# Will this change to a Trainium2 kernel pass its check?

The kernel runs 3 model parts in a row (persimmon, moonl, qwen317) on the 8 cores of one Trainium2 chip. It is written with Tile and Bass and kept as a source tree under src/, which a build step joins into one file. The check builds it, runs it in the instruction-level simulator with the race detector on, and compares the outputs with a reference. The source before the change passes.

## The change

~~~diff
--- a/src/common/consts.py
+++ b/src/common/consts.py
@@ -24,7 +24,7 @@
         return lambda: ctx.nc.vector.tensor_copy(self.vec[:, first : first + count], self.raw[:, first : first + count])
     def first(self, ctx):
         nc = ctx.nc
-        self.widen_first = self._load(ctx, FIRST, "scalar")
+        self.widen_first = self._load(ctx, FIRST, "gpsimd")
         nc.scalar.preload_act_table_set("natural_log_exp_and_others")
         nc.gpsimd.memset(self.ident[:], 1.0)
         nc.gpsimd.affine_select(self.ident[:], self.ident[:], pattern=[[-1, P]], compare_op=ALU.is_equal,
--- a/src/common/exchange.py
+++ b/src/common/exchange.py
@@ -26,24 +26,27 @@
 def scatter(ctx, stream, out, in_, pattern="R p S f -> S p R f", **sizes):
     with Exchange(ctx, [out], stream) as ex:
         return ex.scatter(out, in_, pattern, **sizes)
-def publish(ctx, n, mine, tiles, behind):
-    tc, nc = ctx.tc, ctx.nc
-    whole = nc.dram_tensor(f"whole_{n}", [tiles, CORES, OWN, mine.shape[-1]], BF)
-    flat = whole[:, :, :, :].rearrange("i r j f -> (i r j) f")
-    with tc.collective(replica_groups=GROUP, shared_outs=[flat], sems=1, stream=f"publish_{n}") as cc:
+def to_rank0(ctx, stream, slot, mine, whole, behind=None, then=lambda: None):
+    tc = ctx.tc
+    with tc.collective(replica_groups=GROUP, shared_outs=[whole], sems=1, stream=stream) as cc:
         (got,) = cc.sems
         for arm in tc.SwitchCoreId([mybir.EngineType.Pool], n=128):
             rank = arm.logical % CORES
-            own = whole[:, rank, :, :].rearrange("i j f -> (i j) f") if tiles == 1 else whole[:, rank, :, :]
             if rank:
                 peer = get_cc_xor_peer_info(arm.logical, rank)
-                send = cc.remote_dma(own, mine, remote_sem=got, pid=peer.peer_pid, routing_id=peer.peer_routing_id,
+                send = cc.remote_dma(slot(rank), mine, remote_sem=got, pid=peer.peer_pid, routing_id=peer.peer_routing_id,
                                      dma_engine_mask=peer.peer_dma_mask)
             else:
                 total = sum(bin(get_cc_xor_peer_info(arm.logical + r, r).peer_dma_mask).count("1") for r in range(1, CORES))
-                cc.wait_entry_barrier(synchronizes=[flat])
-                send = nc.gpsimd.dma_start(out=own, in_=mine)
-                cc.wait_inc(got, total, acquire=[flat])
-                nc.gpsimd.dma_start(out=ctx.outs[n][:, :], in_=flat)
-            order.after(ctx, send, behind, "the weights go first")
+                cc.wait_entry_barrier(synchronizes=[whole])
+                send = ctx.nc.gpsimd.dma_start(out=slot(0), in_=mine)
+                cc.wait_inc(got, total, acquire=[whole])
+                then()
+            if behind is not None:
+                order.after(ctx, send, behind, "others have the DMA engines")
+def publish(ctx, n, mine, tiles, behind):
+    whole = ctx.nc.dram_tensor(f"whole_{n}", [tiles, CORES, OWN, mine.shape[-1]], BF)
+    flat = whole[:, :, :, :].rearrange("i r j f -> (i r j) f")
+    to_rank0(ctx, f"publish_{n}", lambda rank: whole[:, rank, :, :], mine, flat, behind,
+             lambda: ctx.nc.gpsimd.dma_start(out=ctx.outs[n][:, :], in_=flat))
 
--- a/src/common/places.py
+++ b/src/common/places.py
@@ -5,7 +5,7 @@
 CONST = {
     "ident": _const(0, 256), "mask": _const(256, 256), "ones": _const(512, 256), "pick": _const(768, 32),
     "vec": _const(800, 480), "eps": (32 / 1024, 1280 / 1024, 1312 / 1024), "own16": _const(1344, 32), "own": _const(1376, 192),
-    "source": _const(9248, 256), "vec_rows": _const(1632, 256), "vec_raw": _const(1888, 256), "pick_i": _const(2848, 1152),
+    "source": _const(9248, 64), "vec_rows": _const(1632, 256), "vec_raw": _const(1888, 256), "pick_i": _const(2848, 1152),
     "stats": (160 / 1024, *((2144 + 160 * i) / 1024 for i in range(4))),
     "rows": _const(4000, 4096),
     "x_own": _const(8096, 4096),
@@ -38,14 +38,14 @@
     "m_qT": (2, A + 10), "m_rot": (1.5, A + 12), "m_t1": (3, A + 13.5), "m_t2": (3, W + 121.5), "m_rotT": (1, W + 124.5),
     "m_qL": (5.75, A + 32), "m_p": (1.25, A + 56, A + 57.25, A + 58.5), "m_pT": (2, A + 18, A + 20), "m_mixL": (5.75, A + 24),
     "m_mixT": (2, A + 30), "m_one": (1 / 32, *(A + 55 + i / 32 for i in range(16))), "m_sq": (1, A + 38),
-    "m_x3": (6, A + 32), "m_n3": (3, A + 39), "m_h3": (2, A + 42), "m_h3_all": (5, *(W + 88.5 + 5 * k for k in range(3))),
+    "m_x3": (6, A + 32), "m_n3": (3, A + 39), "m_h3": (2, A + 42), "m_h3_all": (15, W + 88.5),
     "m_hid": (5, A + 44), "m_th": (1.25, A + 10, A + 11.25), "m_gate": (1.25, A + 12.5, A + 13.75),
     "m_part": (3, A + 55, A + 58), "m_arrived": (3, A, A + 3, A + 6, A + 16, A + 19), "m_y1": (3, W + 116),
 }
 QWEN = {
     "k_past": (4, W + 106.5, W + 110.5, W + 84, A + 10), "v_past": (16, W),
     "kT": (8, W + 16, A + 24), "q_w_qkv": (16, W + 60), "q_w_o": (8, W + 76),
-    "q_sums": (1 / 32, A + 61), "q_sq": (1, A + 22.5), "q_n": (4, W + 119), "q_n_all": (4, W + 24), "q_x_all": (3, W + 28),
+    "q_sums": (1 / 32, A + 61), "q_sq": (1, A + 22.5), "q_n": (4, W + 119), "q_hT_own": (0.5, W + 123), "q_hT": (4, W + 24),
     "q_h": (4, W + 31), "q_part": (1, W + 35), "q_arrived": (8, W + 36), "q_y2": (1, W + 44), "q_one": (0.125, W + 45),
     "q_qk": (1, W + 45.125), "q_u": (1, W + 46.125), "q_t": (1, W + 47.125), "q_sq2": (1, W + 48.125), "q_qkv": (0.75, W + 49.125),
     "q_qm": (1, W + 50), "q_p": (1, W + 51), "q_pT": (1, W + 52), "q_dot": (0.5, W + 53), "q_fresh": (0.0625, W + 53.5),
--- a/src/moonl/attention.py
+++ b/src/moonl/attention.py
@@ -32,13 +32,14 @@
     plan.mixL = ctx.tile("m_mixL", [P, c.LT, 2, c.PAIRS, c.MY_TOKENS], BF)
     one_bank, two_banks = Banks(ctx, "m_s", [0, 1, 2, 3]), Banks(ctx, "m_s2", [0, 2])
     ps_t, ps_m, waiting, pTs = Banks(ctx, "m_pT", [4, 5]), Banks(ctx, "m_mix", [6, 7]), [], {}
-    def finish():
+    def turn_next():
         i, par, p = waiting.pop(0)
         if i not in pTs:
             pTs[i] = ctx.tile("m_pT", [P, c.TILES, 2, c.ROWS], BF)
         turn_p(ctx, i, par, p, pTs[i], ps_t)
         if par:
-            mix(ctx, plan, i, pTs[i], ps_m)
+            turned.append(i)
+    turned = []
     with ctx.tc.manual_schedule(engines={mybir.EngineType.PE}):
         for i in ORDER:
             n = 128 * (i + 1)
@@ -47,10 +48,18 @@
                 p, one = ctx.tile("m_p", [c.ROWS, c.TOKENS], BF), ctx.tile("m_one", [P, 8], F32)
                 softmax.rows(ctx, p[:, :n], s[:, :n], one[: c.ROWS, :], ctx.nc.vector)
                 waiting.append((i, par, p))
+                if turned:
+                    t = turned.pop(0)
+                    mix(ctx, plan, t, pTs[t], ps_m)
                 if len(waiting) > BEHIND:
-                    finish()
+                    turn_next()
         while waiting:
-            finish()
+            turn_next()
+            if turned and len(waiting) % 2:
+                t = turned.pop(0)
+                mix(ctx, plan, t, pTs[t], ps_m)
+        for t in turned:
+            mix(ctx, plan, t, pTs[t], ps_m)
 def lift(ctx, plan):
     nc, n = ctx.nc, c.MY_TOKENS
     plan.mixT, ring = ctx.tile("m_mixT", [P, c.HEADS, n], BF), Banks(ctx, "m_lift", [0, 2])
--- a/src/moonl/oproj.py
+++ b/src/moonl/oproj.py
@@ -3,7 +3,7 @@
 from src.common.exchange import Exchange
 from src.common.types import ACT, AX, BF, CORES, F32, P
 from src.moonl import config as c
-STEP = 4
+CHUNKS = (2, 4, 6)
 def project(ctx, plan):
     nc, n, one = ctx.nc, c.MY_TOKENS, ctx.tile("m_one", [P, 8], F32)
     ring = Banks(ctx, "m_x3", [4, 5, 6])
@@ -26,10 +26,11 @@
         nc.vector.tensor_scalar_mul(rows[:, 512 * k : 512 * k + 512], y[:], one[:n, 4:5])
     for k, y in enumerate(ys):
         nc.scalar.copy(plan.x3[:, 512 * k : 512 * k + 512], y[:])
-    own = ctx.tile("m_h3", [P, c.KT * n], BF)
-    turn.with_gain(ctx, Banks(ctx, "m_turn3", [0, 1]), rows, lambda k: own[:, k * n : k * n + n], "moonl_g_m", step=STEP)
-    plan.hg = [ctx.tile("m_h3_all", [P, CORES, STEP * n], BF) for _ in range(c.KT // STEP)]
-    with Exchange(ctx, [h[:] for h in plan.hg], "m_norm") as ex:
-        for k, h in enumerate(plan.hg):
-            plan.hg_arrived = ex.gather(h[:], own[:, k * STEP * n : (k + 1) * STEP * n])
+    own, whole = ctx.tile("m_h3", [P, c.KT * n], BF), ctx.tile("m_h3_all", [P, CORES * c.KT * n], BF)
+    turn.with_gain(ctx, Banks(ctx, "m_turn3", [0, 1]), rows, lambda k: own[:, k * n : k * n + n], "moonl_g_m", step=2)
+    cuts = [sum(CHUNKS[:k]) for k in range(len(CHUNKS) + 1)]
+    plan.hg = [(lo, hi, whole[:, CORES * n * lo : CORES * n * hi].rearrange("p (r f) -> p r f", r=CORES)) for lo, hi in zip(cuts, cuts[1:])]
+    with Exchange(ctx, [h for _, _, h in plan.hg], "m_norm") as ex:
+        for lo, hi, h in plan.hg:
+            plan.hg_arrived = ex.gather(h, own[:, lo * n : hi * n])
 
--- a/src/moonl/up.py
+++ b/src/moonl/up.py
@@ -1,7 +1,6 @@
 from src.common.arena import Banks
 from src.common.types import ACT, ALU, BF, CORES, F32, OWN, P
 from src.moonl import config as c
-from src.moonl.oproj import STEP
 def finish(ctx, plan, m, half, gate, up):
     nc, n = ctx.nc, c.MY_TOKENS
     th, g = ctx.tile("m_th", [P, 4, n], F32), ctx.tile("m_gate", [P, 4, n], F32)
@@ -19,12 +18,11 @@
         step = 1 if m == 0 else len(plan.hg)
         for first in range(0, len(plan.hg), step):
             for (half, part), y in ys.items():
-                for chunk in range(first, first + step):
-                    h4 = plan.hg[chunk][:].rearrange("p r (k t) -> p r k t", t=n)
-                    for k in range(STEP):
-                        kt = STEP * chunk + k
-                        nc.tensor.matmul(y[:], plan.w_gu[:, part, kt, 128 * m : 128 * m + 128], h4[:, 4 * half : 4 * half + 4, k, :],
-                                         start=kt == 0, stop=kt == c.KT - 1)
+                for lo, hi, h in plan.hg[first : first + step]:
+                    h4 = h.rearrange("p r (k t) -> p r k t", t=n)
+                    for k in range(lo, hi):
+                        nc.tensor.matmul(y[:], plan.w_gu[:, part, k, 128 * m : 128 * m + 128], h4[:, 4 * half : 4 * half + 4, k - lo, :],
+                                         start=k == 0, stop=k == c.KT - 1)
         for half in range(2):
             finish(ctx, plan, m, half, ys[half, 0], ys[half, 1])
 
--- a/src/persimmon/attention.py
+++ b/src/persimmon/attention.py
@@ -52,8 +52,8 @@
         normed[0] = ln1.rows(ctx, plan, 0)
         for half, on in enumerate(("act", "dve")):
             ln1.transpose(ctx, plan, 0, normed[0], half, early, on)
-        order.behind(ctx, ctx.const.widen_first(), plan.last_norm, "DVE takes the first tile ahead of the vectors")
         ln1.share_moments(ctx, plan)
+        order.behind(ctx, ctx.const.widen_first(), plan.own_moments, "DVE takes the moments ahead of the vectors")
         qkv.bias_rows(ctx, plan, Banks(ctx, "bias", [6, 7]))
         qkv.scale_weights(ctx, plan)
         for i in range(AHEAD):
@@ -90,9 +90,12 @@
                     normed[ahead + 1] = ln1.rows(ctx, plan, ahead + 1)
                 if len(turned_p) > (0 if project else 1):
                     mix_next()
+                if i >= c.TILES - 2 and h % 2:
+                    begin_next.pop(0)()
         while waiting or turned_p:
             if waiting:
                 turn_next()
             mix_next()
-        begin_next()
+        for begin in begin_next:
+            begin()
 
--- a/src/persimmon/heads.py
+++ b/src/persimmon/heads.py
@@ -5,25 +5,26 @@
 def load_tables(ctx, plan):
     plan.cs, plan.gains = ctx.tile("cs", [P, c.TILES, 2, c.ROT], BF), ctx.tile("gains", [P, 2, c.HEAD], BF)
     for n, name in enumerate(("cos", "sin")):
-        small(ctx, plan.cs[:, :, n, :], ctx.ins[f"persimmon_{name}"].rearrange("(i p) d -> p i d", p=P))
+        small(ctx, plan.cs[:, :, n, :], ctx.ins[f"persimmon_{name}"].rearrange("(i p) d -> p i d", p=P), "gpsimd")
     for n, name in enumerate(("g_qn", "g_kn")):
-        small(ctx, plan.gains[:, n, :], ctx.ins[f"persimmon_{name}"].unsqueeze(0).broadcast_to([P, c.HEAD]))
+        small(ctx, plan.gains[:, n, :], ctx.ins[f"persimmon_{name}"].unsqueeze(0).broadcast_to([P, c.HEAD]), "gpsimd")
 def tables(ctx, plan):
     nc, cs, gains = ctx.nc, plan.cs, plan.gains
     plan.table = ctx.tile("table", [P, c.TILES, 2, c.HEAD], F32)
     plan.swing = ctx.tile("swing", [P, c.TILES, 2, 2 * c.ROT], F32)
-    first = []
+    all_ops = []
     for n, factor in enumerate((c.SCALE, 1.0)):
         g = lambda a, b: gains[:, n, a:b].unsqueeze(1).broadcast_to([P, c.TILES, b - a])
         full, swing = plan.table[:, :, n, :], plan.swing[:, :, n, :]
         for half in range(2):
             lo, hi = 16 * half, 16 * half + 16
-            first.append(nc.vector.scalar_tensor_tensor(full[:, :, lo:hi], cs[:, :, 0, :], factor, g(lo, hi), ALU.mult, ALU.mult))
+            all_ops.append(nc.vector.scalar_tensor_tensor(full[:, :, lo:hi], cs[:, :, 0, :], factor, g(lo, hi), ALU.mult, ALU.mult))
             other = 16 - lo
-            nc.vector.scalar_tensor_tensor(swing[:, :, lo:hi], cs[:, :, 1, :], factor * (2 * half - 1), g(other, other + 16),
-                                           ALU.mult, ALU.mult)
-        nc.vector.tensor_scalar_mul(full[:, :, 32:], g(32, 64), factor)
-    order.behind(ctx, first[0], plan.last_norm, "DVE takes the norm ahead of the tables")
+            all_ops.append(nc.vector.scalar_tensor_tensor(swing[:, :, lo:hi], cs[:, :, 1, :], factor * (2 * half - 1),
+                                                          g(other, other + 16), ALU.mult, ALU.mult))
+        all_ops.append(nc.vector.tensor_scalar_mul(full[:, :, 32:], g(32, 64), factor))
+    for op in all_ops:
+        order.behind(ctx, op, plan.last_norm, "DVE takes the norm ahead of the tables")
 def norm_and_turn(ctx, plan, i, qk):
     nc = ctx.nc
     sq, qn, one = ctx.tile("sq", [P, 512], F32), ctx.tile("qn", [P, 512], F32), ctx.tile("stats", [P, 40], F32)
--- a/src/persimmon/ln1.py
+++ b/src/persimmon/ln1.py
@@ -5,11 +5,12 @@
     n, st = x.shape[0], ctx.tile("stats", [P, 40], F32)
     per, mv = st[:, 0:24].rearrange("p (a b) -> p a b", b=6), st[:n, 24:26]
     norms.moments(ctx, [x[:, 512 * k : 512 * k + 512] for k in range(4)], n, per, mv)
-    ctx.nc.vector.tensor_copy(out[:, 0:1], mv[:, 0:1])
+    last = ctx.nc.vector.tensor_copy(out[:, 0:1], mv[:, 0:1])
     norms.inverse_root(ctx, out[:, 1:2], mv[:, 1:2], c.EPS)
+    return last
 def share_moments(ctx, plan):
     own = ctx.tile("moments", [c.MY_TOKENS, 2], F32)
-    moments(ctx, plan.x, own)
+    plan.own_moments = moments(ctx, plan.x, own)
     plan.moments = ctx.tile("all_moments", [P, c.TILES, 2], F32)
     exchange.gather(ctx, "moments", plan.moments[:], own[:], "R (i j) f -> S (R j) i f", j=OWN)
 def rows(ctx, plan, i):
--- a/src/persimmon/loads.py
+++ b/src/persimmon/loads.py
@@ -7,10 +7,10 @@
         plan.xs[i] = ctx.tile("x", [P, c.WIDTH], BF)
         ctx.stream.load(plan.xs[i][:], ctx.ins["persimmon_x"][128 * i : 128 * i + 128, :])
 def own_rows(ctx, plan):
-    pid = ctx.nc.gpsimd.partition_id()
+    pid = ctx.nc.scalar.partition_id()
     plan.x = ctx.tile("x_own", [c.MY_TOKENS, c.WIDTH], BF)
     for i in range(c.TILES):
-        small(ctx, plan.x[OWN * i : OWN * i + OWN, :], ctx.ins["persimmon_x"][bass.ds(pid * OWN + 128 * i, OWN), :], "gpsimd")
+        small(ctx, plan.x[OWN * i : OWN * i + OWN, :], ctx.ins["persimmon_x"][bass.ds(pid * OWN + 128 * i, OWN), :])
 def qkv(ctx, plan, names):
     if "q" in names:
         plan.w_in = ctx.tile("w_qkv_in", [P, 3, c.KT, c.MY_COLS], BF)
--- a/src/persimmon/oproj.py
+++ b/src/persimmon/oproj.py
@@ -3,13 +3,15 @@
 from src.common.types import BF, CORES, F32, P
 from src.persimmon import config as c
 def begin(ctx, plan):
-    nc, n = ctx.nc, c.MY_TOKENS
-    ring = Banks(ctx, "x1_ps", [0, 1, 2, 3])
-    plan.x1_ps = [ring.next([n, 512], F32) for _ in range(4)]
-    for a, y in enumerate(plan.x1_ps):
-        cols = slice(512 * a, 512 * a + 512)
-        nc.tensor.matmul(y[:], ctx.const.ones[32:33, :n], plan.rows[32:33, cols], start=True, stop=False)
-        nc.tensor.matmul(y[:], ctx.const.ident[:n, :n], plan.x[:, cols], start=False, stop=False)
+    ring, plan.x1_ps = Banks(ctx, "x1_ps", [0, 1, 2, 3]), []
+    return [lambda a=a, step=step: _begin(ctx, plan, ring, a, step) for a in range(4) for step in range(2)]
+def _begin(ctx, plan, ring, a, step):
+    n, cols = c.MY_TOKENS, slice(512 * a, 512 * a + 512)
+    if step == 0:
+        plan.x1_ps.append(ring.next([n, 512], F32))
+        ctx.nc.tensor.matmul(plan.x1_ps[a][:], ctx.const.ones[32:33, :n], plan.rows[32:33, cols], start=True, stop=False)
+    else:
+        ctx.nc.tensor.matmul(plan.x1_ps[a][:], ctx.const.ident[:n, :n], plan.x[:, cols], start=False, stop=False)
 def run(ctx, plan):
     n, got = c.MY_TOKENS, ctx.tile("mix_in", [P, CORES, c.PAIRS * c.MY_TOKENS], BF)
     exchange.scatter(ctx, "mix", got[:], plan.send[:].rearrange("p s a i j -> p s (a i j)"))
--- a/src/persimmon/qkv.py
+++ b/src/persimmon/qkv.py
@@ -1,10 +1,11 @@
-from src.common import evac, turn
+from src.common import evac, order, turn
 from src.common.types import BF, F32, P
 from src.persimmon import config as c
 def scale_weights(ctx, plan):
     plan.w_qkv = ctx.tile("w_qkv", [P, 3, c.KT, c.MY_COLS], BF)
     for k in range(c.KT):
-        ctx.nc.vector.tensor_scalar_mul(plan.w_qkv[:, :, k, :], plan.w_in[:, :, k, :], ctx.const.col("persimmon_g_a", k))
+        mul = ctx.nc.vector.tensor_scalar_mul(plan.w_qkv[:, :, k, :], plan.w_in[:, :, k, :], ctx.const.col("persimmon_g_a", k))
+        order.behind(ctx, mul, plan.own_moments, "DVE takes the own moments first")
 def bias_rows(ctx, plan, ring):
     nc = ctx.nc
     col = ctx.tile("b_col", [P, c.KT, 32], BF)
--- a/src/qwen317/loads.py
+++ b/src/qwen317/loads.py
@@ -1,3 +1,4 @@
+import concourse.bass as bass
 from src.common import evac, order
 from src.common.arena import Banks
 from src.common.stream import small
@@ -31,15 +32,16 @@
         evac.copy(ctx, plan.kT[quarter // 2][:, at : at + 2, :], ps[:])
 def masks(ctx, plan):
     g = ctx.nc.gpsimd
-    plan.of_batch, plan.source = ctx.tile("of_batch", [P, c.BATCH, c.PAIR], BF), ctx.tile("source", [P, c.ROWS], BF)
+    plan.of_batch, plan.source = ctx.tile("of_batch", [P, c.BATCH, c.PAIR], BF), ctx.tile("source", [P, c.PAIR], BF)
     plan.own_row, plan.head = ctx.tile("own_row", [P, c.PAIR], BF), ctx.tile("head", [P, 2], F32)
     def where(tile, pattern, base, row, op=ALU.is_equal, fill=0.0):
         g.affine_select(tile, tile, pattern=pattern, compare_op=op, fill=fill, base=base, channel_multiplier=row)
     g.memset(plan.of_batch[:], 1.0)
     for d in range(c.HEADS_A_KEY):
         where(plan.of_batch[:, :, 16 * d : 16 * d + 16], [[1, 16], [-1, 16]], 0, 0)
-    g.memset(plan.source[:], 1.0)
-    where(plan.source[:], [[0, c.ROWS // 16], [-1, 16]], -OWN * c.SOURCE, 1)
+    g.memset(plan.source[:], 0.0)
+    pid, rows = ctx.nc.sync.partition_id(), slice(OWN * c.SOURCE, OWN * c.SOURCE + OWN)
+    ctx.stream.load(plan.source[64:80, :OWN], ctx.const.ident[rows, bass.ds(pid * OWN, OWN)])
     g.memset(plan.own_row[:], 0.0)
     by_four = plan.own_row[:].rearrange("p (d e f) -> p d e f", d=2, f=4)
     for n in range(c.GROUPS):
--- a/src/qwen317/out.py
+++ b/src/qwen317/out.py
@@ -2,22 +2,25 @@
 from src.common.arena import Banks
 from src.common.types import BF, CORES, F32, P
 from src.qwen317 import config as c
+from src.qwen317.take import OWN
+def begin(ctx, plan, y1):
+    plan.part_ps, plan.parts = Banks(ctx, "q_o", [4]).next([P, 512], F32), ctx.tile("q_arrived", [P, CORES, 512], BF)
+    ctx.nc.gpsimd.memset(plan.parts[:], 0.0)
+    for a in range(4):
+        lo = 512 * a % c.BEFORE
+        ctx.nc.tensor.matmul(plan.part_ps[32 * a : 32 * a + 32, :], plan.source[OWN, :], y1[OWN, lo : lo + 512], start=True, stop=False)
 def run(ctx, plan):
-    nc = ctx.nc
-    ps = Banks(ctx, "q_o", [4]).next([P, 512], F32)
+    nc, ps = ctx.nc, plan.part_ps
     for d in range(2):
         for a in range(4):
             nc.tensor.matmul(ps[32 * a : 32 * a + 32, :], plan.mix[:, 16 * d : 16 * d + 32], plan.w_o[:, d, 512 * a : 512 * a + 512],
-                             start=d == 0, stop=d == 1)
-    part, got = ctx.tile("q_part", [P, 512], BF), ctx.tile("q_arrived", [P, CORES, 512], BF)
+                             start=False, stop=d == 1)
+    part = ctx.tile("q_part", [P, 512], BF)
     nc.scalar.copy(part[:], ps[:])
+    exchange.to_rank0(ctx, "out", lambda r: plan.parts[:, r, :], part[:], plan.parts[:])
     y = Banks(ctx, "q_y2", [0]).next([P, 512], F32)
-    for a in range(4):
-        lo = 512 * a % c.BEFORE
-        nc.tensor.matmul(y[32 * a : 32 * a + 32, :], plan.source[:, :32], plan.x[:, lo : lo + 512], start=True, stop=False)
-    exchange.gather(ctx, "out", got[:], part[:])
     for r in range(CORES):
-        nc.tensor.matmul(y[:], ctx.const.ident[:], got[:, r, :], start=False, stop=r == CORES - 1)
+        nc.tensor.matmul(y[:], ctx.const.ident[:], plan.parts[:, r, :], start=r == 0, stop=r == CORES - 1)
     y2 = ctx.tile("q_y2", [P, 512], BF)
     nc.vector.tensor_copy(y2[:], y[:])
     for a in range(4):
--- a/src/qwen317/take.py
+++ b/src/qwen317/take.py
@@ -1,7 +1,6 @@
-from src.common import norms
+from src.common import exchange, norms
 from src.common.arena import Banks
-from src.common.exchange import Exchange
-from src.common.types import ACT, ALU, BF, F32, P
+from src.common.types import ACT, ALU, BF, CORES, F32, P
 from src.qwen317 import config as c
 OWN = slice(64, 80)
 def squares(ctx, plan, y1, a):
@@ -17,19 +16,16 @@
     n = ctx.tile("q_n", [P, c.WIDTH], BF)
     nc.vector.tensor_scalar_mul(n[OWN, : c.BEFORE], y1[OWN, :], s[OWN, 5:6])
     nc.vector.tensor_copy(n[OWN, c.BEFORE :], n[OWN, : c.WIDTH - c.BEFORE])
-    plan.n, plan.x = ctx.tile("q_n_all", [P, c.WIDTH], BF), ctx.tile("q_x_all", [P, c.BEFORE], BF)
-    with Exchange(ctx, [plan.n[:], plan.x[:]], "take") as ex:
-        ex.gather(plan.n[:], n[OWN, :], "R j f -> S (R j) f")
-        plan.x_arrived = ex.gather(plan.x[:], y1[OWN, :], "R j f -> S (R j) f")
-def turn(ctx, plan):
-    plan.h, ring = ctx.tile("q_h", [P, c.KT, c.ROWS], BF), Banks(ctx, "q_hT", [0, 1, 2, 3])
-    spread = plan.n[:].rearrange("t (p k) -> t k p", k=c.KT)
-    for k in range(0, c.KT, 4):
-        ps = ring.next([P, 4, c.ROWS], F32)
-        for a in range(4):
-            ctx.nc.tensor.matmul(ps[:, a, :], spread[:, k + a, :], plan.source[:], start=True, stop=True)
-        if k % 8:
-            ctx.nc.vector.tensor_copy(plan.h[:, k : k + 4, :], ps[:])
-        else:
-            ctx.nc.scalar.copy(plan.h[:, k : k + 4, :], ps[:])
+    spread, ps = n[OWN, :].rearrange("t (p k) -> t k p", k=c.KT), Banks(ctx, "q_hT", [7]).next([P, c.KT, c.BATCH], BF)
+    for k in range(c.KT):
+        nc.tensor.transpose(ps[:, k, :], spread[:, k, :], ctx.const.ident[OWN, OWN])
+    own, plan.hT = ctx.tile("q_hT_own", [P, c.KT * c.BATCH], BF), ctx.tile("q_hT", [P, CORES, c.KT * c.BATCH], BF)
+    nc.vector.tensor_copy(own[:], ps[:].rearrange("p k b -> p (k b)"))
+    plan.arrived = exchange.gather(ctx, "take", plan.hT[:], own[:])
+def copies(ctx, plan):
+    plan.h = ctx.tile("q_h", [P, c.KT, c.ROWS], BF)
+    got = plan.hT[:, c.SOURCE, :].rearrange("p (k b) -> p k b", b=c.BATCH)
+    for lo, engine in ((0, ctx.nc.vector.tensor_copy), (8, ctx.nc.scalar.copy)):
+        out = plan.h[:, lo : lo + 8, :].rearrange("p k (r b) -> p k r b", b=c.BATCH)
+        engine(out, got[:, lo : lo + 8, :].unsqueeze(2).broadcast_to([P, 8, c.ROWS // c.BATCH, c.BATCH]))
 
--- a/src/schedule.py
+++ b/src/schedule.py
@@ -27,7 +27,7 @@
     loads.biases(ctx, plan)
     ctx.const.rest(ctx)
     loads.o(ctx, plan)
-    attention.run(ctx, plan, lambda: oproj.begin(ctx, plan))
+    attention.run(ctx, plan, oproj.begin(ctx, plan))
     loads.up(ctx, plan)
     loads.down(ctx, plan)
     m_loads.tables(ctx, after)
@@ -76,10 +76,11 @@
     exchange.publish(ctx, 0, plan.y0[:], p.TILES, plan.hg_arrived)
     m_down.run(ctx, plan, lambda a: take.squares(ctx, after, plan.y, a), lambda: take.send(ctx, after, plan.y))
 def qwen(ctx, before, plan):
-    take.turn(ctx, plan)
+    out.begin(ctx, plan, before.y)
+    take.copies(ctx, plan)
     ps = q_heads.project(ctx, plan)
     q_heads.norm_and_turn(ctx, plan, ps)
-    exchange.publish(ctx, 1, before.y[:], m.TILES, plan.x_arrived)
+    exchange.publish(ctx, 1, before.y[:], m.TILES, plan.arrived)
     q_attention.run(ctx, plan)
     out.run(ctx, plan)
 def run(ctx):
~~~

## Review

The change touches placement, exchanges, queues and engine order in several files. First the placement table of src/common/places.py: which tiles share bytes with source, m_h3_all, q_hT_own, q_hT and the tiles around them?

~~~text
$ cat -n src/common/places.py | sed -n '1,80p'
1	SBUF_KB = 207.5
2	W, A = 16.5, 145.0
3	def _const(byte, size):
4	    return (size / 1024, byte / 1024)
5	CONST = {
6	    "ident": _const(0, 256), "mask": _const(256, 256), "ones": _const(512, 256), "pick": _const(768, 32),
7	    "vec": _const(800, 480), "eps": (32 / 1024, 1280 / 1024, 1312 / 1024), "own16": _const(1344, 32), "own": _const(1376, 192),
8	    "source": _const(9248, 256), "vec_rows": _const(1632, 256), "vec_raw": _const(1888, 256), "pick_i": _const(2848, 1152),
9	    "stats": (160 / 1024, *((2144 + 160 * i) / 1024 for i in range(4))),
10	    "rows": _const(4000, 4096),
11	    "x_own": _const(8096, 4096),
12	    "q_raw": _const(8096, 1024), "own_row": _const(9120, 64), "head": _const(9184, 32), "head_block": _const(9216, 32),
13	    "table": _const(12192, 3072), "swing": _const(15264, 1536),
14	    "m_turn_k": _const(12192, 512), "m_turn_q": _const(12704, 512), "m_cs": _const(13216, 256),
15	    "q_table": _const(13472, 2048), "of_batch": _const(15520, 1024),
16	}
17	PERSIMMON = {
18	    "w_qkv_in": (24, W + 24), "w_qkv": (24, W),
19	    "w_o": (16, *(W + 24 + 16 * a for a in range(4))),
20	    "w_up": (16, *(W + 88.5 + 16 * m for m in range(2))),
21	    "w_down": (8, W, W + 8, W + 16, W + 120.5),
22	    "h": (24, A), "b_qkv": (1.5, A + 59.5), "bias": (1.5, W + 124.5), "moments": (1 / 32, W + 126), "first_moments": (1 / 32, W + 126.125), "all_moments": (1 / 16, W + 126.25), "b_col": (1, W + 126.5),
23	    "x": (4, *(W + 88.5 + 4 * i for i in range(6))), "n1": (4, *(W + 112.5 + 4 * i for i in range(3))),
24	    "qkT": (6, A + 24), "v": (3, A + 30), "sq": (2, A + 33, A + 35), "qn": (2, A + 37, A + 39), "turned": (1, A + 41, A + 42),
25	    "tmp": (2, A + 43, A + 45), "p": (1.5, A + 47, A + 48.5, A + 50), "pT": (1.5, A + 51.5, A + 53, A + 54.5),
26	    "one": (1 / 32, *(A + 56 + i / 32 for i in range(16))), "mix_out": (3, A + 56.5), "mix_in": (3, A + 59.5),
27	    "cs": (0.5, A + 33), "gains": (0.5, A + 35),
28	    "x1": (8, A + 24), "n2": (4, A + 32), "h2": (3, A + 36), "h2_all": (24, A),
29	    "hid": (12, A + 39), "relu": (1.5, A + 51, A + 52.5, A + 54), "y0": (4, A + 51),
30	    "part": (6, A + 56, A + 32), "arrived": (6, *(A + 6 * a for a in range(4))),
31	}
32	MOONL = {
33	    "m_w_q": (54, W + 24), "m_w_kv": (10.5, W + 78),
34	    "m_w_lift": (18, W + 88.5), "m_w_kT": (9, W + 106.5),
35	    "m_w_o": (12, W, W + 12, A + 39),
36	    "m_w_gu": (24, W + 24), "m_w_down": (12, W + 48),
37	    "m_n1": (3, W + 115.5), "m_h": (2, W + 118.5), "m_lat_own": (1, W + 120.5), "m_lat": (5, A), "m_latT": (5, A + 5),
38	    "m_qT": (2, A + 10), "m_rot": (1.5, A + 12), "m_t1": (3, A + 13.5), "m_t2": (3, W + 121.5), "m_rotT": (1, W + 124.5),
39	    "m_qL": (5.75, A + 32), "m_p": (1.25, A + 56, A + 57.25, A + 58.5), "m_pT": (2, A + 18, A + 20), "m_mixL": (5.75, A + 24),
40	    "m_mixT": (2, A + 30), "m_one": (1 / 32, *(A + 55 + i / 32 for i in range(16))), "m_sq": (1, A + 38),
41	    "m_x3": (6, A + 32), "m_n3": (3, A + 39), "m_h3": (2, A + 42), "m_h3_all": (5, *(W + 88.5 + 5 * k for k in range(3))),
42	    "m_hid": (5, A + 44), "m_th": (1.25, A + 10, A + 11.25), "m_gate": (1.25, A + 12.5, A + 13.75),
43	    "m_part": (3, A + 55, A + 58), "m_arrived": (3, A, A + 3, A + 6, A + 16, A + 19), "m_y1": (3, W + 116),
44	}
45	QWEN = {
46	    "k_past": (4, W + 106.5, W + 110.5, W + 84, A + 10), "v_past": (16, W),
47	    "kT": (8, W + 16, A + 24), "q_w_qkv": (16, W + 60), "q_w_o": (8, W + 76),
48	    "q_sums": (1 / 32, A + 61), "q_sq": (1, A + 22.5), "q_n": (4, W + 119), "q_n_all": (4, W + 24), "q_x_all": (3, W + 28),
49	    "q_h": (4, W + 31), "q_part": (1, W + 35), "q_arrived": (8, W + 36), "q_y2": (1, W + 44), "q_one": (0.125, W + 45),
50	    "q_qk": (1, W + 45.125), "q_u": (1, W + 46.125), "q_t": (1, W + 47.125), "q_sq2": (1, W + 48.125), "q_qkv": (0.75, W + 49.125),
51	    "q_qm": (1, W + 50), "q_p": (1, W + 51), "q_pT": (1, W + 52), "q_dot": (0.5, W + 53), "q_fresh": (0.0625, W + 53.5),
52	    "q_mix": (0.125, W + 53.625),
53	}
54	PLACES = CONST | PERSIMMON | MOONL | QWEN
~~~

The listing gives the table before the change; in the diff, q_hT takes W+24 to W+28 and m_h3_all 15 KB from W+88.5, while source shrinks from 256 to 64 bytes at 9248. Next, src/qwen317/out.py: which banks and tiles does it use?

~~~text
$ cat -n src/qwen317/out.py | sed -n '1,40p'
1	from src.common import exchange
2	from src.common.arena import Banks
3	from src.common.types import BF, CORES, F32, P
4	from src.qwen317 import config as c
5	def run(ctx, plan):
6	    nc = ctx.nc
7	    ps = Banks(ctx, "q_o", [4]).next([P, 512], F32)
8	    for d in range(2):
9	        for a in range(4):
10	            nc.tensor.matmul(ps[32 * a : 32 * a + 32, :], plan.mix[:, 16 * d : 16 * d + 32], plan.w_o[:, d, 512 * a : 512 * a + 512],
11	                             start=d == 0, stop=d == 1)
12	    part, got = ctx.tile("q_part", [P, 512], BF), ctx.tile("q_arrived", [P, CORES, 512], BF)
13	    nc.scalar.copy(part[:], ps[:])
14	    y = Banks(ctx, "q_y2", [0]).next([P, 512], F32)
15	    for a in range(4):
16	        lo = 512 * a % c.BEFORE
17	        nc.tensor.matmul(y[32 * a : 32 * a + 32, :], plan.source[:, :32], plan.x[:, lo : lo + 512], start=True, stop=False)
18	    exchange.gather(ctx, "out", got[:], part[:])
19	    for r in range(CORES):
20	        nc.tensor.matmul(y[:], ctx.const.ident[:], got[:, r, :], start=False, stop=r == CORES - 1)
21	    y2 = ctx.tile("q_y2", [P, 512], BF)
22	    nc.vector.tensor_copy(y2[:], y[:])
23	    for a in range(4):
24	        (nc.sync, nc.scalar)[a % 2].dma_start(out=ctx.outs[2][:, 512 * a : 512 * a + 512], in_=y2[32 * a : 32 * a + 16, :])
~~~

out.begin will use bank 4 and q_arrived early. Every PSUM ring of the tree: which banks does each Banks call name, and which share bank 4 or 7 with out.begin and take.send?

~~~text
$ grep -rnE 'Banks\(|def (begin|behind|after)' src
src/qwen317/attention.py:7:    ps = Banks(ctx, "q_qT", [5]).next([P, c.ROWS], BF)
src/qwen317/attention.py:11:    s = Banks(ctx, "q_s", [6]).next([c.ROWS, c.PAST], F32)
src/qwen317/attention.py:33:    ps, pT = Banks(ctx, "q_pT", [7]).next([P, c.ST, c.ROWS], BF), ctx.tile("q_pT", [P, c.ST, c.ROWS], BF)
src/qwen317/attention.py:37:    out = Banks(ctx, "q_mix", [5]).next([P, 2, c.BATCH], F32)
src/qwen317/take.py:25:    plan.h, ring = ctx.tile("q_h", [P, c.KT, c.ROWS], BF), Banks(ctx, "q_hT", [0, 1, 2, 3])
src/qwen317/heads.py:6:    ps = Banks(ctx, "q_qkv", [4]).next([c.ROWS, 4, c.HEAD], F32)
src/qwen317/out.py:7:    ps = Banks(ctx, "q_o", [4]).next([P, 512], F32)
src/qwen317/out.py:14:    y = Banks(ctx, "q_y2", [0]).next([P, 512], F32)
src/moonl/latent.py:22:    turn.with_gain(ctx, Banks(ctx, "m_turn", [6, 7]), plan.n1, lambda k: plan.h[:, k, :], "moonl_g_a")
src/moonl/latent.py:25:    ps = Banks(ctx, "m_kv", [0]).next([n, c.LAT + c.ROT], F32)
src/moonl/latent.py:39:    plan.latT, ring = ctx.tile("m_latT", [P, c.LT + 1, c.TOKENS], BF), Banks(ctx, "m_latT", [6, 7])
src/moonl/down.py:30:    ring, sums = Banks(ctx, "m_down", [0, 1, 2, 3]), Banks(ctx, "m_sum", [4, 5, 6])
src/moonl/query.py:7:    plan.qT, ring = ctx.tile("m_qT", [P, c.HEADS, n], BF), Banks(ctx, "m_q", [4, 5])
src/moonl/query.py:16:    rot, ring = ctx.tile("m_rot", [n, c.HEADS, c.ROT], BF), Banks(ctx, "m_rot", [1, 2])
src/moonl/query.py:26:    ps = Banks(ctx, "m_rotT", [3]).next([P, c.PAIRS, n], BF)
src/moonl/query.py:32:    plan.qL, ring = ctx.tile("m_qL", [P, c.LT, c.TILES, 2, c.PAIRS, 16], BF), Banks(ctx, "m_qL", [0, 1, 2, 4, 5])
src/moonl/up.py:16:    plan.hid, ring = ctx.tile("m_hid", [P, c.HT, c.TILES, CORES, OWN], BF), Banks(ctx, "m_gu", [2, 3, 4, 5, 6, 7])
src/moonl/attention.py:33:    one_bank, two_banks = Banks(ctx, "m_s", [0, 1, 2, 3]), Banks(ctx, "m_s2", [0, 2])
src/moonl/attention.py:34:    ps_t, ps_m, waiting, pTs = Banks(ctx, "m_pT", [4, 5]), Banks(ctx, "m_mix", [6, 7]), [], {}
src/moonl/attention.py:56:    plan.mixT, ring = ctx.tile("m_mixT", [P, c.HEADS, n], BF), Banks(ctx, "m_lift", [0, 2])
src/moonl/loads.py:40:    plan.w_kT, ring = ctx.tile("m_w_kT", [P, c.HEADS, c.LAT], BF), Banks(ctx, "m_kT", [6, 7])
src/moonl/oproj.py:9:    ring = Banks(ctx, "m_x3", [4, 5, 6])
src/moonl/oproj.py:30:    turn.with_gain(ctx, Banks(ctx, "m_turn3", [0, 1]), rows, lambda k: own[:, k * n : k * n + n], "moonl_g_m", step=STEP)
src/schedule.py:67:    ring = Banks(ctx, "kT", [2, 3])
src/common/order.py:4:def behind(ctx, later, earlier, reason):
src/common/order.py:6:def after(ctx, later, earlier, reason):
src/persimmon/down.py:31:    ring, sums = Banks(ctx, "down", [0, 1, 2, 3]), Banks(ctx, "sum", [4, 5])
src/persimmon/ln2.py:27:    own, ring = ctx.tile("h2", [P, c.KT * n], BF), Banks(ctx, "turn2", [6, 7])
src/persimmon/up.py:16:    ring = Banks(ctx, "up", [0, 1, 2, 3, 4, 5])
src/persimmon/attention.py:33:    ps_qk, ps_v, ps_t, ps_m = (Banks(ctx, name, [bank]) for name, bank in (("qk", 0), ("v", 1), ("turn", 6), ("mix", 7)))
src/persimmon/attention.py:34:    one_bank, two_banks, ps_ln = Banks(ctx, "s", [2, 3, 4]), Banks(ctx, "s2", [2, 4]), Banks(ctx, "ln1", [5])
src/persimmon/attention.py:35:    early, waiting, turned_p, turned, normed = Banks(ctx, "ln1", [2, 3, 4, 5]), [], [], {}, {}
src/persimmon/attention.py:46:    def after_quarter(project, n):
src/persimmon/attention.py:57:        qkv.bias_rows(ctx, plan, Banks(ctx, "bias", [6, 7]))
src/persimmon/oproj.py:5:def begin(ctx, plan):
src/persimmon/oproj.py:7:    ring = Banks(ctx, "x1_ps", [0, 1, 2, 3])
~~~

The Banks list shows bank 4 named twice in the qwen part: q_o, which the change moves to out.begin, and q_qkv in src/qwen317/heads.py line 6. How does arena.py place a bank and a tile?

~~~text
$ cat -n src/common/arena.py | sed -n '1,80p'
1	from contextlib import ExitStack
2	from src.common.places import PLACES, SBUF_KB
3	KB = 1024
4	BANK = 2 * KB
5	SIZE = {"bfloat16": 2, "float32": 4}
6	class Arena:
7	    def __init__(self, tc):
8	        self.stack, self.count, self.turns = ExitStack(), 0, {}
9	        self.sb = self.stack.enter_context(tc.sbuf_pool(name="arena", bufs=1))
10	        self.ps = self.stack.enter_context(tc.psum_pool(name="banks", bufs=1))
11	    def _tag(self, name):
12	        self.count += 1
13	        return f"{name}_{self.count}"
14	    def tile(self, name, shape, dtype):
15	        size, *slots = PLACES[name]
16	        turn = self.turns[name] = self.turns.get(name, -1) + 1
17	        offset, need = int(slots[turn % len(slots)] * KB), SIZE[dtype.name]
18	        for n in shape[1:]:
19	            need *= n
20	        assert need <= size * KB and offset + need <= SBUF_KB * KB and offset % 32 == 0, (name, need, size, offset)
21	        return self.sb.tile(shape, dtype, name=name, tag=self._tag(name), offset=offset)
22	    def bank(self, name, shape, dtype, bank):
23	        return self.ps.tile(shape, dtype, name=name, tag=self._tag(name), offset=bank * BANK)
24	    def close(self):
25	        self.stack.close()
26	class Banks:
27	    def __init__(self, ctx, name, banks):
28	        self.mem, self.name, self.banks, self.turn = ctx.mem, name, list(banks), 0
29	    def next(self, shape, dtype):
30	        bank = self.banks[self.turn % len(self.banks)]
31	        self.turn += 1
32	        return self.mem.bank(self.name, shape, dtype, bank)
~~~

Next, src/qwen317/heads.py: which instructions write and read the q_qkv bank, and what do later qwen steps need from them?

~~~text
$ cat -n src/qwen317/heads.py | sed -n '1,60p'
1	from src.common import norms
2	from src.common.arena import Banks
3	from src.common.types import ACT, ALU, BF, F32
4	from src.qwen317 import config as c
5	def project(ctx, plan):
6	    ps = Banks(ctx, "q_qkv", [4]).next([c.ROWS, 4, c.HEAD], F32)
7	    for k in range(c.KT):
8	        ctx.nc.tensor.matmul(ps[:], plan.h[:, k, :], plan.w_qkv[:, k, :], start=k == 0, stop=k == c.KT - 1)
9	    return ps
10	def norm_and_turn(ctx, plan, ps):
11	    nc = ctx.nc
12	    one = plan.one = ctx.tile("q_one", [c.ROWS, 32], F32)
13	    qk, u, t, sq = (ctx.tile(name, [c.ROWS, 2, c.HEAD], F32) for name in ("q_qk", "q_u", "q_t", "q_sq2"))
14	    plan.qkv = ctx.tile("q_qkv", [c.ROWS, 3, c.HEAD], BF)
15	    nc.vector.tensor_scalar_mul(u[:, 0, :], ps[:, 1, :], plan.head[:, 1:2])
16	    nc.vector.scalar_tensor_tensor(qk[:, 0, :], ps[:, 0, :], plan.head[:, 0:1], u[:, 0, :], ALU.mult, ALU.add)
17	    nc.scalar.copy(qk[:, 1, :], ps[:, 2, :])
18	    for n in range(2):
19	        nc.scalar.activation(sq[:, n, :], qk[:, n, :], ACT.Square, accum_out=one[:, n : n + 1])
20	    norms.inverse_root(ctx, one[:, 2:4], one[:, 0:2], c.EPS, 1.0 / c.HEAD)
21	    nc.scalar.copy(plan.qkv[:, 2, :], ps[:, 3, :])
22	    nc.vector.tensor_tensor(u[:], qk[:], plan.table[:, :, 0, :], ALU.mult)
23	    for lo, other in ((0, 64), (64, 0)):
24	        nc.vector.tensor_tensor(t[:, :, lo : lo + 64], qk[:, :, other : other + 64], plan.table[:, :, 1, lo : lo + 64], ALU.mult)
25	    nc.vector.tensor_tensor(u[:], u[:], t[:], ALU.add)
26	    for n in range(2):
27	        nc.vector.tensor_scalar_mul(plan.qkv[:, n, :], u[:, n, :], one[:, 2 + n : 3 + n])
~~~

Also src/qwen317/attention.py: what makes plan.mix, the operand of the closing matmuls in bank 4, and from which tiles?

~~~text
$ cat -n src/qwen317/attention.py | sed -n '1,60p'
1	from src.common import evac
2	from src.common.arena import Banks
3	from src.common.types import ACT, ALU, AX, BF, F32, P
4	from src.qwen317 import config as c
5	def scores(ctx, plan):
6	    nc, one = ctx.nc, plan.one
7	    ps = Banks(ctx, "q_qT", [5]).next([P, c.ROWS], BF)
8	    nc.tensor.transpose(ps[:], plan.qkv[:, 0, :], ctx.const.ident[:])
9	    qm = ctx.tile("q_qm", [P, c.BATCH, c.PAIR], BF)
10	    nc.vector.tensor_tensor(qm[:], ps[:, : c.PAIR].unsqueeze(1).broadcast_to([P, c.BATCH, c.PAIR]), plan.of_batch[:], ALU.mult)
11	    s = Banks(ctx, "q_s", [6]).next([c.ROWS, c.PAST], F32)
12	    for b in range(c.BATCH):
13	        g = b % c.GROUPS
14	        nc.tensor.matmul(s[32 * g : 32 * g + 32, :], qm[:, b, :], plan.kT[b // 8][:, b % 8, :], start=b < c.GROUPS,
15	                         stop=b >= c.BATCH - c.GROUPS)
16	    dot = ctx.tile("q_dot", [c.ROWS, c.HEAD], F32)
17	    nc.vector.tensor_tensor(dot[:], plan.qkv[:, 0, :], plan.qkv[:, 1, :], ALU.mult)
18	    nc.vector.reduce_sum(one[:, 12:13], dot[:], axis=AX.X)
19	    return s
20	def softmax(ctx, plan, s):
21	    nc, one = ctx.nc, plan.one
22	    plan.p, plan.fresh = ctx.tile("q_p", [c.ROWS, c.PAST], BF), ctx.tile("q_fresh", [c.ROWS, c.PAIR], BF)
23	    nc.vector.reduce_max(one[:, 13:14], s[:], axis=AX.X)
24	    nc.vector.tensor_scalar(one[:, 14:15], one[:, 13:14], one[:, 12:13], -1.0, ALU.max, ALU.mult)
25	    nc.scalar.activation(plan.p[:], s[:], ACT.Exp, bias=one[:, 14:15], scale=1.0, accum_out=one[:, 15:16])
26	    nc.scalar.activation(one[:, 16:17], one[:, 12:13], ACT.Exp, bias=one[:, 14:15], scale=1.0)
27	    nc.vector.tensor_tensor(one[:, 17:18], one[:, 15:16], one[:, 16:17], ALU.add)
28	    nc.vector.reciprocal(one[:, 18:19], one[:, 17:18])
29	    nc.vector.tensor_scalar_mul(plan.p[:], plan.p[:], one[:, 18:19])
30	    nc.vector.tensor_scalar(plan.fresh[:], plan.own_row[:], one[:, 16:17], one[:, 18:19], ALU.mult, ALU.mult)
31	def mix(ctx, plan):
32	    nc = ctx.nc
33	    ps, pT = Banks(ctx, "q_pT", [7]).next([P, c.ST, c.ROWS], BF), ctx.tile("q_pT", [P, c.ST, c.ROWS], BF)
34	    for k in range(c.ST):
35	        nc.tensor.transpose(ps[:, k, :], plan.p[:, 128 * k : 128 * k + 128], ctx.const.ident[:])
36	    evac.copy(ctx, pT[:], ps[:])
37	    out = Banks(ctx, "q_mix", [5]).next([P, 2, c.BATCH], F32)
38	    nc.tensor.matmul(out[:].rearrange("p d b -> p (d b)"), plan.qkv[:, 2, :], plan.fresh[:], start=True, stop=False)
39	    by_head = pT[:].rearrange("p k (g d b) -> p k g d b", g=c.GROUPS, d=2)
40	    for b in range(c.BATCH):
41	        for k in range(c.ST):
42	            nc.tensor.matmul(out[:, :, b], plan.v_past[:, b, k, :], by_head[:, k, b % c.GROUPS, :, b], start=False,
43	                             stop=b == c.BATCH - 1 and k == c.ST - 1)
44	    plan.mix = ctx.tile("q_mix", [P, 3 * c.BATCH], BF)
45	    nc.gpsimd.memset(plan.mix[:, c.PAIR :], 0.0)
46	    evac.copy(ctx, plan.mix[:, : c.PAIR], out[:].rearrange("p d b -> p (d b)"))
47	def run(ctx, plan):
48	    s = scores(ctx, plan)
49	    softmax(ctx, plan, s)
50	    mix(ctx, plan)
~~~

q_o and q_qkv each fill the same 2 KB bank at 4, and q_qkv now comes between two writes of q_o while its matmul result feeds plan.mix, so a cycle of slot waits or a clash is the weightiest hazard. Where do the docs say what happens with tiles at one offset?

~~~text
$ grep -rnE 'offset|deadlock|overlapp|releas' docs
(library or docs, not printed)
~~~

Also src/persimmon/attention.py: in which rounds of the loop do banks 0 to 3 still serve qk, v and scores when the change opens x1_ps early?

~~~text
$ cat -n src/persimmon/attention.py | sed -n '1,80p'
1	from concourse import mybir
2	from src.common import evac, order, softmax, turn
3	from src.common.arena import Banks
4	from src.common.types import BF, CORES, F32, P
5	from src.persimmon import config as c
6	from src.persimmon import heads, ln1, qkv
7	BEHIND, AHEAD = 2, 2
8	def scores(ctx, plan, i, h, ring):
9	    nc, n = ctx.nc, 128 * (i + 1)
10	    pair, lo = h // 2, 64 * (h % 2)
11	    q = plan.qkT[lo : lo + 64, pair, 128 * i : 128 * i + 128]
12	    s = ring.next([P, max(n, 512)], F32)
13	    for a in range(0, n, 512):
14	        b = min(a + 512, n)
15	        nc.tensor.matmul(s[:, a:b], q, plan.qkT[lo : lo + 64, c.PAIRS + pair, a:b], start=True, stop=b < n)
16	    nc.tensor.matmul(s[:, n - 128 : n], ctx.const.ident[:], ctx.const.mask[:], start=False, stop=True)
17	    return s
18	def turn_p(ctx, i, p, ps_t):
19	    ps, pT = ps_t.next([P, c.TILES, P], BF), ctx.tile("pT", [P, c.TILES, P], BF)
20	    turn.blocks(ctx, ps, p, 0, i + 1)
21	    evac.copy(ctx, pT[:, : i + 1, :], ps[:, : i + 1, :], on="act")
22	    return pT
23	def mix(ctx, plan, i, h, pT, out):
24	    lo = 64 * (h % 2)
25	    for k in range(i + 1):
26	        ctx.nc.tensor.matmul(out[lo : lo + 64, :], plan.v[:, k, 64 * h : 64 * h + 64], pT[:, k, :], start=k == 0, stop=k == i)
27	def run(ctx, plan, begin_next):
28	    nc = ctx.nc
29	    plan.qkT = ctx.tile("qkT", [P, 2 * c.PAIRS, c.TOKENS], BF)
30	    plan.v = ctx.tile("v", [P, c.TILES, c.MY_COLS], BF)
31	    plan.send = ctx.tile("mix_out", [P, CORES, c.PAIRS, c.TILES, 16], BF)
32	    plan.h = ctx.tile("h", [P, c.KT, c.TOKENS], BF)
33	    ps_qk, ps_v, ps_t, ps_m = (Banks(ctx, name, [bank]) for name, bank in (("qk", 0), ("v", 1), ("turn", 6), ("mix", 7)))
34	    one_bank, two_banks, ps_ln = Banks(ctx, "s", [2, 3, 4]), Banks(ctx, "s2", [2, 4]), Banks(ctx, "ln1", [5])
35	    early, waiting, turned_p, turned, normed = Banks(ctx, "ln1", [2, 3, 4, 5]), [], [], {}, {}
36	    def turn_next():
37	        i, h, p = waiting.pop(0)
38	        turned_p.append((i, h, turn_p(ctx, i, p, ps_t)))
39	    def mix_next():
40	        i, h, pT = turned_p.pop(0)
41	        if h % 2 == 0:
42	            plan.out = ps_m.next([P, P], F32)
43	        mix(ctx, plan, i, h, pT, plan.out)
44	        if h % 2:
45	            evac.copy(ctx, plan.send[:, :, h // 2, i, :], plan.out[:].rearrange("p (s j) -> p s j", j=16), on="dve")
46	    def after_quarter(project, n):
47	        if n == 1:
48	            turned[project.i] = heads.norm_and_turn(ctx, plan, project.i, project.qk)
49	        if n == 3:
50	            evac.copy(ctx, plan.v[:, project.i, :], project.v[:, 0, :], on="act")
51	    with ctx.tc.manual_schedule(engines={mybir.EngineType.PE}):
52	        normed[0] = ln1.rows(ctx, plan, 0)
53	        for half, on in enumerate(("act", "dve")):
54	            ln1.transpose(ctx, plan, 0, normed[0], half, early, on)
55	        order.behind(ctx, ctx.const.widen_first(), plan.last_norm, "DVE takes the first tile ahead of the vectors")
56	        ln1.share_moments(ctx, plan)
57	        qkv.bias_rows(ctx, plan, Banks(ctx, "bias", [6, 7]))
58	        qkv.scale_weights(ctx, plan)
59	        for i in range(AHEAD):
60	            project = qkv.Project(ctx, plan, i, ps_qk, ps_v)
61	            for n in range(4):
62	                project.quarter(n)
63	                if i:
64	                    after_quarter(project, n)
65	            normed[i + 1] = ln1.rows(ctx, plan, i + 1)
66	            if i == 0:
67	                heads.tables(ctx, plan)
68	                for n in range(4):
69	                    after_quarter(project, n)
70	            for half, on in enumerate(("act", "dve")):
71	                ln1.transpose(ctx, plan, i + 1, normed[i + 1], half, early, on)
72	        normed[AHEAD + 1] = ln1.rows(ctx, plan, AHEAD + 1)
73	        for i in range(c.TILES):
74	            qkv.transpose(ctx, plan, i, turned[i], ps_t)
75	            project = qkv.Project(ctx, plan, i + AHEAD, ps_qk, ps_v) if i + AHEAD < c.TILES else None
76	            for h in range(c.MY_HEADS):
77	                n, ahead = 128 * (i + 1), i + AHEAD + 1
78	                s = scores(ctx, plan, i, h, one_bank if n <= 512 else two_banks)
79	                p, one = ctx.tile("p", [P, c.TOKENS], BF), ctx.tile("one", [P, 4], F32)
80	                softmax.rows(ctx, p[:, :n], s[:, :n], one, nc.vector)
~~~

The grep pointed to docs/trainium-docs/programming-models/02-tile.md, lines 46 to 65, on tiles at an offset; attention.py showed qk in bank 0, v in bank 1, two-bank scores from banks 2 and 4. What does the page say of a write to a newer tile that overlaps an older one?

~~~text
$ cat -n docs/trainium-docs/programming-models/02-tile.md | sed -n '22,90p'
(library or docs, not printed)
~~~

The page says of tiles placed with offset= that a tile's first write waits for the last use of tiles written earlier on its bytes. The sizes in the config files: what are ROWS, PAIR, KT and BEFORE, which fix the banks and bytes?

~~~text
$ grep -rnE '^[A-Z_, ]+ = ' src
src/qwen317/config.py:1:BATCH, WIDTH, HEAD, PAST, HEADS_A_KEY = 16, 2048, 128, 512, 2
src/qwen317/config.py:2:BEFORE = 1536
src/qwen317/config.py:3:EPS = 1e-6
src/qwen317/config.py:4:SCALE = 0.088388348
src/qwen317/config.py:5:KT = WIDTH // 128
src/qwen317/config.py:6:ST = PAST // 128
src/qwen317/config.py:7:GROUPS = 4
src/qwen317/config.py:8:PAIR = HEADS_A_KEY * BATCH
src/qwen317/config.py:9:ROWS = GROUPS * PAIR
src/qwen317/config.py:10:SOURCE = 7
src/qwen317/config.py:11:EIGHT = ("core_a", "core_b", "hbm")
src/qwen317/config.py:12:SHARDS = {
src/qwen317/take.py:6:OWN = slice(64, 80)
src/moonl/latent.py:5:CHUNKS = c.WIDTH // 512
src/moonl/down.py:6:ORDER = (4, 0, 1, 2, 3)
src/moonl/config.py:2:TOKENS, WIDTH, HEADS, NOPE, ROT, LAT, HIDDEN = 640, 1536, 12, 128, 64, 384, 4096
src/moonl/config.py:3:HEAD_Q = NOPE + ROT
src/moonl/config.py:4:EPS = 1e-6
src/moonl/config.py:5:SCALE = 0.093819419
src/moonl/config.py:6:TILES = TOKENS // 128
src/moonl/config.py:7:KT = WIDTH // 128
src/moonl/config.py:8:LT = LAT // 128
src/moonl/config.py:9:PAIRS = HEADS // 2
src/moonl/config.py:10:MY_TOKENS = TILES * OWN
src/moonl/config.py:11:ROWS = PAIRS * OWN
src/moonl/config.py:12:MY_HIDDEN = HIDDEN // CORES
src/moonl/config.py:13:HT = MY_HIDDEN // 128
src/moonl/config.py:14:EIGHT = ("core_a", "core_b", "hbm")
src/moonl/config.py:15:SHARDS = {"moonl_w_gate": (None, EIGHT), "moonl_w_up": (None, EIGHT), "moonl_w_down": (EIGHT, None)}
src/moonl/attention.py:6:ORDER = (4, 3, 2, 1, 0)
src/moonl/attention.py:7:BEHIND = 2
src/moonl/oproj.py:6:STEP = 4
src/common/arena.py:3:KB = 1024
src/common/arena.py:4:BANK = 2 * KB
src/common/arena.py:5:SIZE = {"bfloat16": 2, "float32": 4}
src/common/order.py:2:_SYNC = mybir.DependencyInfo(mybir.DependencyClass.Sync, mybir.DependencyReason.DATA)
src/common/order.py:3:_NOSYNC = mybir.DependencyInfo(mybir.DependencyClass.NoSync, mybir.DependencyReason.SCHED_ONLY)
src/common/consts.py:3:FIRST = [("persimmon_g_a", 16), ("persimmon_b_a", 16)]
src/common/consts.py:4:LATER = [("persimmon_g_m", 16), ("persimmon_b_m", 16), ("moonl_g_a", 12), ("moonl_g_m", 12), ("qwen317_g_a", 16)]
src/common/consts.py:5:BLOCKS = [("persimmon_b_up", 8), ("moonl_g_c", 3)]
(81 lines in all)
~~~

ROWS is 128, so q_qkv fills bank 4. The tail of src/schedule.py: what stands between the take and the end of the kernel?

~~~text
$ cat -n src/schedule.py | sed -n '78,110p'
78	def qwen(ctx, before, plan):
79	    take.turn(ctx, plan)
80	    ps = q_heads.project(ctx, plan)
81	    q_heads.norm_and_turn(ctx, plan, ps)
82	    exchange.publish(ctx, 1, before.y[:], m.TILES, plan.x_arrived)
83	    q_attention.run(ctx, plan)
84	    out.run(ctx, plan)
85	def run(ctx):
86	    first, second, third = Persimmon(), Moonl(), Qwen()
87	    finish = persimmon(ctx, first, second)
88	    moonl(ctx, second, third, finish)
89	    qwen(ctx, second, third)
~~~

Also the persimmon sizes: how are MY_HEADS and TILES set, which fix how many begin steps run inside the score loop?

~~~text
$ grep -rnE 'MY_HEADS|TILES|PAIRS|MY_COLS' src/persimmon/config.py
6:TILES = TOKENS // 128
8:MY_HEADS = HEADS // CORES
9:PAIRS = MY_HEADS // 2
10:MY_COLS = MY_HEADS * HEAD
11:MY_TOKENS = TILES * OWN
~~~

The tail of src/schedule.py, with the diff, puts q_heads.project between the new out.begin and out.run. Does the check confirm a cycle on bank 4?

## Verdict

1. The change opens q_o in out.begin, ahead of q_heads.project, instead of at src/qwen317/out.py line 7. The matmuls with plan.source, which wrote q_y2 at line 17, now write q_o there: all four 32-partition strips of the [128, 512] F32 tile in bank 4, with stop=False.
2. Before, q_qkv ([ROWS=128, 4, 128] F32, bank 4, heads.py line 6) was written by project and read by norm_and_turn before q_o was first written, so the bank had one live tile at a time.
3. Now both are live. arena.py lines 22 and 23 place both at 4 * 2048 bytes, 2048 bytes each. The Tile page says of tiles placed with offset= that a first write waits for the last use of tiles written earlier on its bytes. The matmul of heads.py line 8 therefore waits for the copy of q_o in out.run. That copy needs plan.mix, made by q_attention from plan.qkv, which norm_and_turn derives from q_qkv. This is a closed cycle.
4. Persimmon x1_ps: of the eight begin steps, one runs on each odd h of the last two tiles and the rest after the loops; qk and v of banks 0 and 1 are done then, since Project stops at i + AHEAD = TILES. Banks 2 and 3 likely open after the last scores.
5. q_hT, q_arrived, source and m_h3_all have no clash found in the table. The entry barriers, the moments order, the m_pT order and the rank 0 wait were not closed fully and stay open, with less weight than step 3.

Forecast: deadlock.

## The check

~~~text
tile_stack_persimmon_moonl_qwen317.py: 42 modules, 1414 lines
E   concourse.bass_interp.DeadlockException: Deadlock detected!
E   Tile q_qkv_3801 (needed by I-3802, InstMatmult from src/qwen317/heads.py:8) is waiting for a slot of tag 'q_qkv_580' of pool 'banks' (bufs=1); live tiles on the bytes of that tag's free slots: q_o_3791.
E   If tiles on the same bytes must be live at the same time, give one of them other bytes, for example with offset= or a larger ring window.
Core 0 deadlocked waiting for tile slot q_qkv_3801 (space=PSUM, bytes=262144, tag=Some("q_qkv_580_banks_98")) in I-3802
(cores stuck: [0]; every core's waits and its program are in check.log)
1 failed
~~~

## Finding the cause

The check names q_qkv waiting for a slot on whose bytes q_o is live, as the trace had worked out from heads.py line 6 and out.begin. Does the kernel build and pass once q_qkv takes bank 1, which no Banks call of the qwen files names after the change, so that both tiles can be live?

Tile's scheduler stops at the build: tile q_qkv, needed by the matmul of src/qwen317/heads.py line 8, waits for bytes on which q_o is live. Line 6 of that file puts q_qkv in bank 4, and out.begin puts q_o in bank 4 as well. The change has src/schedule.py call out.begin ahead of q_heads.project, so the four matmuls with plan.source write q_o first. Its last use is the scalar copy in out.run, behind matmuls that read plan.mix. plan.mix comes from plan.qkv, which norm_and_turn computes from q_qkv. The bank is thus freed only by work that needs the bank. Before, q_o was opened in out.run, after the reads of q_qkv.

~~~diff
--- a/src/qwen317/heads.py
+++ b/src/qwen317/heads.py
@@ -3,7 +3,7 @@
 from src.common.types import ACT, ALU, BF, F32
 from src.qwen317 import config as c
 def project(ctx, plan):
-    ps = Banks(ctx, "q_qkv", [4]).next([c.ROWS, 4, c.HEAD], F32)
+    ps = Banks(ctx, "q_qkv", [1]).next([c.ROWS, 4, c.HEAD], F32)
     for k in range(c.KT):
         ctx.nc.tensor.matmul(ps[:], plan.h[:, k, :], plan.w_qkv[:, k, :], start=k == 0, stop=k == c.KT - 1)
     return ps
~~~

The cycle on bank 4 goes away, since q_qkv in bank 1 meets banks 5, 6, 7 and 0 of the later qwen steps nowhere and waits for finished moonl down tiles alone. The build should succeed, and the check likely passes; the exchange to rank 0 is the likeliest place for a second fault.

~~~text
tile_stack_persimmon_moonl_qwen317.py: 42 modules, 1414 lines
Relative error of output 0 in the simulator: 3.826e-03
Relative error of output 1 in the simulator: 5.262e-03
Relative error of output 2 in the simulator: 5.652e-03
1 passed
~~~

## Why

The build failed on PSUM bank 4. With the change, out.begin (src/qwen317/out.py) opens and writes q_o there, and src/schedule.py calls it before q_heads.project, whose matmul at src/qwen317/heads.py line 8 writes q_qkv in the same bank. The last use of q_o is the scalar copy in out.run, behind matmuls reading plan.mix; plan.mix needs plan.qkv, which norm_and_turn computes from q_qkv. Tile's scheduler reported q_qkv waiting while q_o was live. With q_qkv moved to bank 1 and nothing else altered, the check passed, so the runs isolate the shared bank.

To carry away: q_o and q_qkv passed in one bank while q_qkv was read before q_o was opened, deadlocked there once q_o was written first and finished after work needing q_qkv, and passed in separate banks.

Read before the verdict: src/common/places.py:1-80, src/qwen317/out.py:1-40, src/common/arena.py:1-80, src/qwen317/heads.py:1-60, src/qwen317/attention.py:1-60, src/persimmon/attention.py:1-80, docs/trainium-docs/programming-models/02-tile.md:22-90, src/schedule.py:78-110.
